# Will this change to a Trainium2 kernel pass its check?

The kernel runs 3 model parts in a row (falcon3, mt5d, qwen306) on the 8 cores of one Trainium2 chip. It is written with Tile and Bass and kept as a source tree under src/, which a build step joins into one file. The check builds it, runs it in the instruction-level simulator with the race detector on, and compares the outputs with a reference. The source before the change passes.

## The change

~~~diff
--- a/src/falcon3/down.py
+++ b/src/falcon3/down.py
@@ -30,13 +30,14 @@
             mm = matmul(k, i, j)
             if j == 7:
                 move(k, i, k.bank[i], k.P.up(mm))
+def fill(k, i):
+    k.P.wait(k.f.bank_free[i % 4])
+    for j in range(8):
+        mm = matmul(k, i, j)
+    return k.P.up(mm)
 def product(k, tiles, by_dve=False):
-    p = k.f
     for i in tiles:
-        k.P.wait(p.bank_free[i % 4])
-        for j in range(8):
-            mm = matmul(k, i, j)
-        move(k, i, k.bank[i % 4], k.P.up(mm), by_dve)
+        move(k, i, k.bank[i % 4], fill(k, i), by_dve)
 def send(k):
     k.x.scatter(k.f.part_in[0][:], k.f.part[0][:], "R p S f -> S p R f")
 def send_rest(k, lo, hi):
--- a/src/mt5d/ffn.py
+++ b/src/mt5d/ffn.py
@@ -67,21 +67,21 @@
         mm = k.pe.matmul(row[:, lo:lo + n], c.ones_f[0:n, :], p.diag[0:n, t, 0:n], start=True, stop=True, skip_group_check=True)
     k.A.wait(k.P.up(mm))
     p.r_in = k.A.up(k.act.copy(p.inv[:], row[:, 0:192]))
-def unit(k, m):
-    p = k.m
-    b = k.bank[m]
+def products(k, m):
+    p, b = k.m, k.bank[m]
     k.P.wait(p.h_in)
     for i, w in enumerate((p.gate, p.up)):
         for j in range(6):
             mm = k.pe.matmul(b[:, 192 * i:192 * i + 192], w[:, j, 128 * m:128 * m + 128], p.h[:, j, :], start=i == 0 and j == 0, stop=j == 5,
                              skip_group_check=True)
-    k.V.wait(k.P.up(mm), p.r_in)
+    return k.P.up(mm)
+def rest(k, full, banks):
+    p, acts = k.m, []
     wide = p.inv[:].unsqueeze(1).to_broadcast([128, 2, 192])
-    k.A.wait(k.V.up(k.dve.tensor_tensor(p.g[m][:], b[:, 0:384].rearrange("p (i n) -> p i n", i=2), wide, ALU.mult)))
-    return k.A.up(k.act.activation(p.act[m][:], p.g[m][:, 0, :], ACT.Gelu_apprx_tanh))
-def rest(k, banks):
-    p = k.m
-    acts = [unit(k, m) for m in range(2)]
+    for m in range(2):
+        k.V.wait(full[m], p.r_in)
+        k.A.wait(k.V.up(k.dve.tensor_tensor(p.g[m][:], k.bank[m][:, 0:384].rearrange("p (i n) -> p i n", i=2), wide, ALU.mult)))
+        acts.append(k.A.up(k.act.activation(p.act[m][:], p.g[m][:, 0, :], ACT.Gelu_apprx_tanh)))
     for m in range(2):
         k.V.wait(acts[m])
         hid = k.V.up(k.dve.tensor_tensor(p.hid[:, m, :], p.act[m][:], p.g[m][:, 1, :], ALU.mult))
--- a/src/schedule.py
+++ b/src/schedule.py
@@ -112,6 +112,7 @@
         q_load.front(k, "kv")
         q_load.values(k, 0, 2)
     m_attention.send(k, 1)
+    down.send_rest(k, 0, 192)
     with Section(k):
         k.turner.run(k, 6, (4, 5, 6))
         down.product(k, (12, 13))
@@ -121,33 +122,31 @@
     m_ffn.send_next(k)
     with Section(k):
         m_ffn.stream(k, (4, 5, 6), 0, 3)
-        m_ffn.rest(k, (4, 5, 6))
-    m_ffn.send(k)
-    down.send_rest(k, 0, 160)
+        tables(k, LN_EXP)
 def qwen306(k):
     p = k.q
     with Section(k):
-        tables(k, LN_EXP)
         q_load.rest(k)
-    with Section(k):
         q_qkv.take_x(k, 4)
-        warm(k, 7, 4)
-        q_qkv.run(k, 4, 5, 6, 3)
-        warm(k, 7, 5)
+        units = [m_ffn.products(k, 0)]
+        q_qkv.run(k, 4, 5, 6, 7)
+        units.append(m_ffn.products(k, 1))
         q_attention.scores(k, 4, 5, 6)
-        warm(k, 7, 7)
+        tiles = [(i, down.fill(k, i)) for i in (14, 15)]
         q_attention.turned(k, 4, 5, 6)
         q_attention.mixed(k, 4)
-        q_ffn.parts(k, p.wo, p.mix, 2, 2, p.part[0], p.mix_in, p.w_in["wo"])
+        q_ffn.parts(k, p.wo, p.mix, 2, 7, p.part[0], p.mix_in, p.w_in["wo"])
     q_ffn.send(k, p.sum1, p.part[0])
     with Section(k):
         k.w.hold_sent(p.part[0])
         q_load.plain(k, "down", "w_down")
-        down.product(k, (14, 15))
-    down.send_rest(k, 160, 368)
-    with Section(k):
-        m_reduce.run(k, (4, 5))
-    y1_in = m_reduce.send(k)
+        tables(k, GELU)
+        m_ffn.rest(k, units, (4, 5, 6))
+        for i, full in tiles:
+            down.move(k, i, k.bank[i % 4], full)
+        tables(k, LN_EXP)
+    m_ffn.send(k)
+    down.send_rest(k, 192, 368)
     with Section(k):
         p.x_in = q_ffn.total(k, p.sum1, 5, p.x, p.x0)
         p.norm.begin(p.x[:], "qwen306_g_m", p.x_in, p.h)
@@ -161,7 +160,9 @@
         warm(k, 7, 8)
     sum2_in = k.x.to_first(p.sum2[:], lambda r: p.sum2[:, r, :], p.part[1][:])
     with Section(k):
+        m_reduce.run(k, (4, 5))
         reduce.rows(k, (5, 6), reduce.add_up(k, 1, 1))
+    y1_in = m_reduce.send(k)
     y0_in = reduce.send(k)
     k.x.first_has(sum2_in, y1_in, y0_in)
     k.is_first = k.sp_rank == 0
~~~

## Review

The diff reorders the calls in src/schedule.py, splits m_ffn.unit and down.product, and moves the PSUM reads later. The first question is what the order of sections around the hunks is, and which banks the calls name.

~~~text
$ cat -n src/schedule.py | sed -n '95,174p'
95	        k.w.hold(p.mix_in)
96	        m_load.plain(k, "wco", "w_co")
97	        m_load.paired(k, "gate", "w_gate")
98	        m_load.paired(k, "up", "w_up")
99	        m_load.plain(k, "down", "w_down")
100	        load.down(k, 2, 4)
101	    m_attention.send(k, 0)
102	    with Section(k):
103	        k.turner.run(k, 10, (0, 1, 2, 5))
104	        down.product(k, (11,))
105	        reduce.copy(k)
106	        q_attention.zeros(k)
107	        q_qkv.gains(k)
108	    with Section(k):
109	        cross.run(k)
110	        k.w.hold(p.mix_in)
111	        q_load.front(k, "q")
112	        q_load.front(k, "kv")
113	        q_load.values(k, 0, 2)
114	    m_attention.send(k, 1)
115	    with Section(k):
116	        k.turner.run(k, 6, (4, 5, 6))
117	        down.product(k, (12, 13))
118	    with Section(k):
119	        k.w.hold(m_ffn.first(k, lambda: tables(k, GELU)))
120	        q_load.values(k, 2, 8)
121	    m_ffn.send_next(k)
122	    with Section(k):
123	        m_ffn.stream(k, (4, 5, 6), 0, 3)
124	        m_ffn.rest(k, (4, 5, 6))
125	    m_ffn.send(k)
126	    down.send_rest(k, 0, 160)
127	def qwen306(k):
128	    p = k.q
129	    with Section(k):
130	        tables(k, LN_EXP)
131	        q_load.rest(k)
132	    with Section(k):
133	        q_qkv.take_x(k, 4)
134	        warm(k, 7, 4)
135	        q_qkv.run(k, 4, 5, 6, 3)
136	        warm(k, 7, 5)
137	        q_attention.scores(k, 4, 5, 6)
138	        warm(k, 7, 7)
139	        q_attention.turned(k, 4, 5, 6)
140	        q_attention.mixed(k, 4)
141	        q_ffn.parts(k, p.wo, p.mix, 2, 2, p.part[0], p.mix_in, p.w_in["wo"])
142	    q_ffn.send(k, p.sum1, p.part[0])
143	    with Section(k):
144	        k.w.hold_sent(p.part[0])
145	        q_load.plain(k, "down", "w_down")
146	        down.product(k, (14, 15))
147	    down.send_rest(k, 160, 368)
148	    with Section(k):
149	        m_reduce.run(k, (4, 5))
150	    y1_in = m_reduce.send(k)
151	    with Section(k):
152	        p.x_in = q_ffn.total(k, p.sum1, 5, p.x, p.x0)
153	        p.norm.begin(p.x[:], "qwen306_g_m", p.x_in, p.h)
154	        warm(k, 7, 3)
155	        factor = p.norm.factors(k.bank[6])
156	        tables(k, SILU)
157	    with Section(k):
158	        hid = q_ffn.hidden(k, factor, 0)
159	    with Section(k):
160	        q_ffn.parts(k, p.down, p.hid, 3, 2, p.part[1], hid, p.w_in["down"])
161	        warm(k, 7, 8)
162	    sum2_in = k.x.to_first(p.sum2[:], lambda r: p.sum2[:, r, :], p.part[1][:])
163	    with Section(k):
164	        reduce.rows(k, (5, 6), reduce.add_up(k, 1, 1))
165	    y0_in = reduce.send(k)
166	    k.x.first_has(sum2_in, y1_in, y0_in)
167	    k.is_first = k.sp_rank == 0
168	    reduce.store(k)
169	    with Section(k):
170	        y2 = q_ffn.total(k, p.sum2, 3, p.y2T, p.x)
171	        q_ffn.rows(k, y2, (5, 6))
172	    m_reduce.store(k)
173	    q_ffn.store(k)
174	def run(tc, ins, outs):
~~~

Lines 115-165 showed the old order: products of 12 and 13 precede the mt5d FFN, and m_reduce.run took banks 4 and 5 directly after the down work. The next question is, from the diff's products and rest, which tiles and waits src/mt5d/ffn.py uses.

~~~text
$ cat -n src/mt5d/ffn.py | sed -n '1,80p'
1	from src.common import norms
2	from src.common.kernel import ACT, ALU
3	from src.common.tokens import pairs
4	from src.mt5d import out
5	from src.mt5d.config import DIM, HALVES
6	def gain(k, n):
7	    return k.c.col("mt5d_g_m").unsqueeze(3).to_broadcast([128, 3, 2, n])
8	def first(k, behind):
9	    p, c = k.m, k.c
10	    b, u, o = k.bank[1], k.bank[2], k.bank[7]
11	    split = "p (r m) n -> p r m n"
12	    k.P.wait(*p.w_in["wco"])
13	    full = k.P.up(out.product(k, out.side_by_side(b, 16), p.wco, p.mix_all[1], range(6), 0, 16))
14	    k.V.wait(full)
15	    x_in = k.V.up(k.dve.tensor_tensor(p.l_x[:], b[:, 0:96].rearrange("p (i n) -> p i n", i=6), p.x[:, :, 0:16], ALU.add))
16	    k.A.wait(x_in)
17	    sq = k.A.up(k.act.activation(p.l_sq[:], p.l_x[:], ACT.Square))
18	    k.V.wait(x_in)
19	    h = k.V.up(k.dve.tensor_tensor(p.l_h[:].rearrange(split, m=2), p.l_x[:].rearrange(split, m=2), gain(k, 16), ALU.mult))
20	    k.P.wait(sq)
21	    for i in range(6):
22	        mm = k.pe.matmul(k.bank[0][:, 0:16], c.ones[:], p.l_sq[:, i, :], start=i == 0, stop=i == 5)
23	    ready = norms.rsqrt(k, p.l_r[:], k.bank[0][:, 0:16], DIM, k.P.up(mm))
24	    behind()
25	    k.P.wait(h, *p.w_in["gate"], *p.w_in["up"])
26	    for n, w in enumerate(t[:, :, 128 * m:128 * m + 128] for t in (p.gate, p.up) for m in range(2)):
27	        for j in range(6):
28	            mm = k.pe.matmul(u[:, 16 * n:16 * n + 16], w[:, j, :], p.l_h[:, j, :], start=n == 0 and j == 0, stop=j == 5, skip_group_check=True)
29	    k.V.wait(k.P.up(mm), ready)
30	    four = "p (i n) -> p i n"
31	    r = p.l_r[:].unsqueeze(1).to_broadcast([128, 4, 16])
32	    k.A.wait(k.V.up(k.dve.tensor_tensor(p.l_g[:].rearrange(four, i=4), u[:, 0:64].rearrange(four, i=4), r, ALU.mult)))
33	    k.V.wait(k.A.up(k.act.activation(p.l_act[:], p.l_g[:, 0:32], ACT.Gelu_apprx_tanh)))
34	    hid = k.V.up(k.dve.tensor_tensor(p.l_hid[:].rearrange("p m n -> p (m n)"), p.l_act[:], p.l_g[:, 32:64], ALU.mult))
35	    k.P.wait(hid, *p.w_in["down"])
36	    for j in range(2):
37	        for i in range(6):
38	            mm = k.pe.matmul(o[:, 16 * i:16 * i + 16], p.down[:, j, pairs(i)], p.l_hid[:, j, :], start=i == 0 and j == 0, stop=j == 1,
39	                             skip_group_check=True)
40	    k.V.wait(k.P.up(mm))
41	    return k.V.up(k.dve.scalar_tensor_tensor(p.next[:], p.l_x[:], c.core[:], o[:, 0:96].rearrange("p (i n) -> p i n", i=6), ALU.mult, ALU.add))
42	def stream(k, banks, column, row):
43	    p, c, sq = k.m, k.c, []
44	    for u, bank in enumerate(banks):
45	        b, at = k.bank[bank], slice(2 * u, 2 * u + 2)
46	        k.V.wait(k.P.up(out.product(k, out.side_by_side(b, 192, 2 * u), p.wco, p.mix_all[1], (2 * u, 2 * u + 1), 0, 192)))
47	        x_in = k.V.up(k.dve.tensor_tensor(p.x[:, at, :], b[:, 0:384].rearrange("p (i n) -> p i n", i=2), p.x[:, at, :], ALU.add))
48	        k.A.wait(x_in)
49	        for m in range(2):
50	            h_in = k.act.activation(p.h[:, 2 * u + m, :], p.x[:, 2 * u + m, :], ACT.Copy, scale=c.col("mt5d_g_m")[:, u, m:m + 1])
51	        p.h_in = k.A.up(h_in)
52	        k.G.wait(x_in)
53	        sq.append(k.G.up(k.pool.tensor_tensor(p.sq[:, at, :], p.x[:, at, :], p.x[:, at, :], ALU.mult)))
54	    col, row = k.bank[column], k.bank[row]
55	    k.P.wait(*sq)
56	    for t, (lo, n) in enumerate(HALVES):
57	        for j in range(6):
58	            mm = k.pe.matmul(col[0:n, t:t + 1], p.sq[:, j, lo:lo + n], c.ones[:, 0:1], start=t == 0 and j == 0, stop=j == 5, skip_group_check=True)
59	    full = k.P.up(mm)
60	    r = [p.small[0:n, 17 + t:18 + t] for t, (_, n) in enumerate(HALVES)]
61	    ready = [norms.power(k, r[t], col[0:n, t:t + 1], DIM, full)[1] for t, (_, n) in enumerate(HALVES)]
62	    for t, (lo, n) in enumerate(HALVES):
63	        k.V.wait(ready[t])
64	        diag = k.V.up(k.dve.tensor_scalar(p.diag[0:n, t, 0:n], c.ident_f[0:n, 0:n], r[t], None, ALU.mult))
65	    k.P.wait(diag)
66	    for t, (lo, n) in enumerate(HALVES):
67	        mm = k.pe.matmul(row[:, lo:lo + n], c.ones_f[0:n, :], p.diag[0:n, t, 0:n], start=True, stop=True, skip_group_check=True)
68	    k.A.wait(k.P.up(mm))
69	    p.r_in = k.A.up(k.act.copy(p.inv[:], row[:, 0:192]))
70	def unit(k, m):
71	    p = k.m
72	    b = k.bank[m]
73	    k.P.wait(p.h_in)
74	    for i, w in enumerate((p.gate, p.up)):
75	        for j in range(6):
76	            mm = k.pe.matmul(b[:, 192 * i:192 * i + 192], w[:, j, 128 * m:128 * m + 128], p.h[:, j, :], start=i == 0 and j == 0, stop=j == 5,
77	                             skip_group_check=True)
78	    k.V.wait(k.P.up(mm), p.r_in)
79	    wide = p.inv[:].unsqueeze(1).to_broadcast([128, 2, 192])
80	    k.A.wait(k.V.up(k.dve.tensor_tensor(p.g[m][:], b[:, 0:384].rearrange("p (i n) -> p i n", i=2), wide, ALU.mult)))
~~~

From the diff's hunk in src/falcon3/down.py, the question is how matmul, move, send and send_rest wait and signal, and how bank_free is set.

~~~text
$ cat -n src/falcon3/down.py | sed -n '1,60p'
1	from src.common.tokens import pairs
2	from src.falcon3.config import DOWN, MT5
3	def move(k, i, b, full, by_dve=False):
4	    p = k.f
5	    line, copy = (k.V, k.dve.tensor_copy) if i % 2 or by_dve else (k.A, k.act.copy)
6	    line.wait(full)
7	    for at, n in ((0, 24), (24, 8)) if i >= MT5 else ((0, 24),):
8	        src = b[:, 8 * at:8 * at + 8 * n].rearrange("p (s n) -> p s n", s=8)
9	        last = copy(p.part[1][:, :, 32 * (i - MT5) + at:32 * (i - MT5) + at + n] if i >= MT5 else p.part[0][:, :, 24 * i:24 * i + 24], src)
10	    p.bank_free[i % 4] = line.up(last)
11	def matmul(k, i, j):
12	    p, n = k.f, 256 if i >= MT5 else 192
13	    part = next(g for g in range(3) if i < DOWN[g + 1])
14	    k.P.wait(p.hid_in[j], p.down_in[part][j])
15	    return k.pe.matmul(k.bank[i % 4][:, 0:n], p.down[part][:, j, pairs(i - DOWN[part])], p.hid[:, j, 0:n], start=j == 0, stop=j == 7)
16	def others(k, bank):
17	    p, b = k.f, k.bank[bank]
18	    for i in range(MT5):
19	        for j in range(8):
20	            mm = k.pe.matmul(b[:, 64 * i:64 * i + 64], p.down[0][:, j, pairs(i)], p.hid[:, j, 192:256], start=i == 0 and j == 0, stop=j == 7,
21	                             skip_group_check=True)
22	    k.A.wait(k.P.up(mm))
23	    out = p.part[1][:, :, 320:368].rearrange("p s (i n) -> p s i n", i=MT5)
24	    k.A.up(k.act.copy(out, b[:, 0:384].rearrange("p (i s n) -> p s i n", i=MT5, s=8)))
25	def first(k):
26	    p = k.f
27	    k.P.wait(*(p.bank_free[i] for i in range(4)))
28	    for j in range(8):
29	        for i in range(4):
30	            mm = matmul(k, i, j)
31	            if j == 7:
32	                move(k, i, k.bank[i], k.P.up(mm))
33	def product(k, tiles, by_dve=False):
34	    p = k.f
35	    for i in tiles:
36	        k.P.wait(p.bank_free[i % 4])
37	        for j in range(8):
38	            mm = matmul(k, i, j)
39	        move(k, i, k.bank[i % 4], k.P.up(mm), by_dve)
40	def send(k):
41	    k.x.scatter(k.f.part_in[0][:], k.f.part[0][:], "R p S f -> S p R f")
42	def send_rest(k, lo, hi):
43	    k.x.scatter(k.f.part_in[1][:, :, lo:hi], k.f.part[1][:, :, lo:hi], "R p S f -> S p R f")
~~~

In src/falcon3/down.py tile i goes to bank i % 4, and part[1] takes columns from 32*(i-MT5); scatter at line 43 slices both ends. In src/mt5d/ffn.py col is bank 0 and row is bank 3 here, and unit ends at 81. The diff moves the cut from 160 to 192: the question is which pieces of part_in src/falcon3/reduce.py reads and on what waits.

~~~text
$ cat -n src/falcon3/reduce.py | sed -n '1,60p'
1	from src.common.arena import BF16
2	from src.common.products import added
3	from src.falcon3.config import MT5, OUT
4	def add_up(k, i, bank):
5	    p, b = k.f, k.bank[bank]
6	    x1 = p.x1_own[:].rearrange("p r (m n) -> p (r m) n", m=2)
7	    if i == 0:
8	        k.V.wait(added(k, b[:, 0:144], lambda s: p.part_in[0][:, s, :], x1[:, 0:MT5, 0:24]))
9	        return k.V.up(k.dve.tensor_copy(k.m.y0[:], b[:, 0:144].rearrange("p (i n) -> p i n", n=24)))
10	    added(k, b[:, 0:320], lambda s: p.part_in[1][:, s, 0:320], x1[:, MT5:OUT, :])
11	    k.V.wait(added(k, b[:, 320:368], lambda s: p.part_in[1][:, s, 320:368], x1[:, 0:MT5, 24:32], first=False))
12	    k.dve.tensor_copy(p.y0T[:, MT5:OUT, :], b[:, 0:320].rearrange("p (i n) -> p i n", n=32))
13	    return k.V.up(k.dve.tensor_copy(p.y0T[:, 0:MT5, 24:32], b[:, 320:368].rearrange("p (i n) -> p i n", n=8)))
14	def copy(k):
15	    k.G.up(k.pool.tensor_copy(k.f.y0T[:, 0:MT5, 0:24], k.m.y0[:]))
16	def rows(k, banks, after):
17	    p, c = k.f, k.c
18	    k.P.wait(after)
19	    for h in range(2):
20	        b = k.bank[banks[h]].bitcast(BF16)
21	        for j in range(8):
22	            full = k.pe.transpose(b[0:32, 128 * j:128 * j + 128], p.y0T[:, 8 * h + j, :], c.ident[:])
23	        src = b[0:32, 0:1024].rearrange("p (c m n) -> p c m n", c=4, m=2)
24	        dst = p.y0r[:, 1024 * h:1024 * h + 1024].rearrange("p (c n m) -> p c m n", c=4, m=2)
25	        line, copy = (k.A, k.act.copy) if h else (k.V, k.dve.tensor_copy)
26	        line.wait(k.P.up(full))
27	        line.up(copy(dst, src))
28	def send(k):
29	    return k.x.to_first(k.y0_all[:, :], lambda r: k.y0_all[32 * r:32 * r + 32, :], k.f.y0r[:])
30	def store(k):
31	    by_token = lambda rows: rows.rearrange("(r j) d -> j r d", r=8)
32	    got = by_token(k.y0_all[:, :])
33	    for lo, hi, rows in ((0, 24, slice(0, 192)), (24, 32, slice(192, 256))):
34	        out = by_token(k.outs[0][rows, :])
35	        for d in range(0, 2048, 1024):
36	            k.sp.dma_start(out=out[:, :, d:d + 1024], in_=got[lo:hi, :, d:d + 1024], cond=k.is_first)
~~~

From k.x.scatter in src/falcon3/down.py, the question is where scatter is defined and where part_in is declared.

~~~text
$ grep -rnE 'def (scatter|first_has|to_first|hold|hold_sent|send|send_next|exchange|wait|up|arrived|landed)\b|part_in|\.scatter\(|mt5d_part|y1_in|\bMT5 =|DOWN =' src
src/schedule.py:150:    y1_in = m_reduce.send(k)
src/schedule.py:166:    k.x.first_has(sum2_in, y1_in, y0_in)
src/schedule.py:182:    into = (*f.mix_all, *f.x1_all, f.ssq_all, f.x1_own, *f.part_in, m.y0_all, m.r_all, *m.mix_all, m.part_in, m.next_in, q.sum1, q.sum2)
src/qwen306/ffn.py:9:def send(k, dst, src):
src/common/lines.py:5:    def up(self, ins, by=1, line=None):
src/common/lines.py:17:    def up(self, ins):
src/common/lines.py:23:    def wait(self, *marks):
src/common/stream.py:19:    def hold(self, *marks):
src/common/stream.py:21:    def hold_sent(self, tensor):
src/common/exchange.py:16:    def send(self, dst, src, late, **pattern):
src/common/exchange.py:27:    def scatter(self, dst, src, pattern):
src/common/exchange.py:29:    def to_first(self, dst, slot, src):
src/common/exchange.py:36:    def first_has(self, *arrivals):
src/mt5d/reduce.py:6:    k.V.wait(added(k, b[:, 0:144], lambda s: p.part_in[:, s, :]))
src/mt5d/reduce.py:15:def send(k):
src/mt5d/plan.py:27:        self.part_in = B.take("m_part_in", [128, 8, 144], BF16, (M_FFN, Q_OUT))
src/mt5d/attention.py:72:def send(k, n):
src/mt5d/ffn.py:101:def send_next(k):
src/mt5d/ffn.py:103:def send(k):
src/mt5d/ffn.py:104:    k.x.scatter(k.m.part_in[:], k.m.part[:].rearrange("p s i n -> p s (i n)"), "R p S f -> S p R f")
src/mt5d/qkv.py:10:def send(k):
src/falcon3/down.py:40:def send(k):
src/falcon3/down.py:41:    k.x.scatter(k.f.part_in[0][:], k.f.part[0][:], "R p S f -> S p R f")
src/falcon3/down.py:43:    k.x.scatter(k.f.part_in[1][:, :, lo:hi], k.f.part[1][:, :, lo:hi], "R p S f -> S p R f")
src/falcon3/reduce.py:8:        k.V.wait(added(k, b[:, 0:144], lambda s: p.part_in[0][:, s, :], x1[:, 0:MT5, 0:24]))
src/falcon3/reduce.py:10:    added(k, b[:, 0:320], lambda s: p.part_in[1][:, s, 0:320], x1[:, MT5:OUT, :])
src/falcon3/reduce.py:11:    k.V.wait(added(k, b[:, 320:368], lambda s: p.part_in[1][:, s, 320:368], x1[:, 0:MT5, 24:32], first=False))
src/falcon3/reduce.py:28:def send(k):
src/falcon3/config.py:5:MT5 = 6
src/falcon3/config.py:6:DOWN = (0, 6, 12, 16)
src/falcon3/plan.py:24:        self.part_in = [a.region(r, at).take(f"f_part_in{i}", [128, 8, n], BF16, live) for i, (r, at, n, live) in enumerate((
src/falcon3/attention.py:47:def send(k, t):
src/falcon3/wo.py:40:def send(k, t):
src/falcon3/wo.py:45:    k.x.scatter(k.f.x1_own[:], k.f.x1b[:], "R p S f -> S p R f")
~~~

The diff moves m_reduce.run and m_reduce.send to after q_ffn's last parts, beside reduce.rows. The question is which sum, tile and bank the mt5d reduce uses and what it waits for.

~~~text
$ cat -n src/mt5d/reduce.py | sed -n '1,50p'
1	from src.common.arena import BF16
2	from src.common.products import added
3	def run(k, banks):
4	    p, c = k.m, k.c
5	    b = k.bank[banks[0]]
6	    k.V.wait(added(k, b[:, 0:144], lambda s: p.part_in[:, s, :]))
7	    total = k.V.up(k.dve.tensor_copy(p.y1T[:], b[:, 0:144].rearrange("p (i n) -> p i n", i=6)))
8	    b = k.bank[banks[1]].bitcast(BF16)
9	    k.P.wait(total)
10	    for i in range(6):
11	        full = k.pe.transpose(b[0:24, 128 * i:128 * i + 128], p.y1T[:, i, :], c.ident[:])
12	    k.A.wait(k.P.up(full))
13	    src = b[0:24, 0:768].rearrange("p (c m n) -> p c m n", c=3, m=2)
14	    k.A.up(k.act.copy(p.y1r[:].rearrange("p (c n m) -> p c m n", c=3, m=2), src))
15	def send(k):
16	    return k.x.to_first(k.y1_all[:, :], lambda r: k.y1_all[24 * r:24 * r + 24, :], k.m.y1r[:])
17	def store(k):
18	    k.sp.dma_start(out=k.outs[1][:, :], in_=k.y1_all[:, :], cond=k.is_first)
~~~

src/mt5d/reduce.py line 14 reads the second bank, 5, on the activation engine, and rows in src/falcon3/reduce.py line 22 writes bank 5 after a wait on V alone. part_in of mt5d is declared for (M_FFN, Q_OUT). The question is where this and the gate, up, h, g tiles lie.

~~~text
$ cat -n src/mt5d/plan.py | sed -n '1,75p'
1	from src.common.arena import BF16, F32
2	from src.common.stages import F_DOWN, F_DOWN2, F_FFN, F_FFN2, F_FRONT, F_WO2, M_CO, M_CROSS, M_FFN, M_MID, M_OUT, M_QKV, M_SELF, Q_ATT, Q_FFN, Q_OUT, Q_QKV
3	class Plan:
4	    def __init__(self, a):
5	        self.w_in = {}
6	        C = a.region("C", 16)
7	        self.mem = C.take("m_mem", [128, 5, 768], BF16, (F_FRONT, F_WO2))
8	        self.memT = C.take("m_memT", [128, 6, 640], BF16, (F_FRONT, F_WO2))
9	        A = a.region("A", 0, 24)
10	        self.wo = A.take("m_wo", [128, 6, 768], BF16, (F_FFN, M_CROSS))
11	        self.wco = A.take("m_wco", [128, 6, 768], BF16, (M_QKV, M_FFN))
12	        self.x = A.take("m_x", [128, 6, 192], F32, (M_MID, Q_FFN))
13	        self.sq = a.region("A", 45.75).take("m_sq", [128, 6, 192], BF16, (M_MID, M_FFN))
14	        self.h = a.region("E", 8).take("m_h", [128, 6, 192], BF16, (M_MID, Q_FFN))
15	        D = a.region("D")
16	        for n in ("wck", "wcv", "wq", "wk", "wv", "wcq"):
17	            setattr(self, n, D.take("m_" + n, [128, 6, 128], BF16, (F_FRONT, M_CROSS)))
18	        self.ck = D.take("m_ck", [128, 640], BF16, (F_FRONT, M_CROSS))
19	        self.cv = D.take("m_cv", [128, 5, 128], BF16, (F_FRONT, M_CROSS))
20	        B = a.region("B0")
21	        self.gate = B.take("m_gate", [128, 6, 256], BF16, (F_FFN2, Q_FFN))
22	        self.up = B.take("m_up", [128, 6, 256], BF16, (F_FFN2, Q_FFN))
23	        self.down = B.take("m_down", [128, 2, 768], BF16, (F_FFN2, Q_FFN))
24	        self.y0_all = B.take("m_y0_all", [128, 8, 144], BF16, (M_QKV, M_CROSS))
25	        self.r_all = B.take("m_r_all", [128, 8, 24], F32, (M_QKV, M_FFN))
26	        self.mix_all = [t.take(f"m_mix_all{i}", [128, 8, 192], BF16, (M_SELF, M_FFN)) for i, t in enumerate((B, D))]
27	        self.part_in = B.take("m_part_in", [128, 8, 144], BF16, (M_FFN, Q_OUT))
28	        self.next_in = B.take("m_next_in", [128, 8, 96], BF16, (M_FFN, Q_QKV))
29	        self.part = B.take("m_part", [128, 8, 6, 24], BF16, (M_SELF, Q_OUT))
30	        self.next = B.take("m_next", [128, 6, 16], BF16, (M_FFN, Q_ATT))
31	        self.hid = B.take("m_hid", [128, 2, 192], BF16, (M_FFN, Q_FFN))
32	        self.l_x = B.take("m_l_x", [128, 6, 16], F32, (M_FFN, M_FFN))
33	        self.l_sq, self.l_h = (B.take("m_l_" + n, [128, 6, 16], BF16, (M_FFN, M_FFN)) for n in ("sq", "h"))
34	        self.l_r, self.l_g = (B.take("m_l_" + n, [128, w], F32, (M_FFN, M_FFN)) for n, w in (("r", 16), ("g", 64)))
35	        self.l_act = B.take("m_l_act", [128, 32], F32, (M_FFN, M_FFN))
36	        self.l_hid = B.take("m_l_hid", [128, 2, 16], BF16, (M_FFN, M_FFN))
37	        self.g = [B.take(f"m_g{i}", [128, 2, 192], F32, (M_FFN, Q_FFN)) for i in range(2)]
38	        self.act = [B.take(f"m_act{i}", [128, 192], F32, (M_FFN, Q_FFN)) for i in range(2)]
39	        S = a.region("S", 4, 4)
40	        live = (F_DOWN2, Q_FFN)
41	        self.y0 = S.take("m_y0", [128, 6, 24], BF16, live)
42	        self.ysq = S.take("m_ysq", [128, 6, 24], BF16, live)
43	        self.r = S.take("m_r", [128, 24], F32, live)
44	        self.small = S.take("m_small", [128, 24], F32, live)
45	        self.qk = S.take("m_qk", [128, 2, 192], BF16, live)
46	        self.mix = S.take("m_mix", [128, 192], BF16, live)
47	        self.inv = S.take("m_inv", [128, 192], F32, live)
48	        self.memT_in, self.cv_in = [], []
49	        S = a.region("S", 13, 8)
50	        self.vT = S.take("m_vT", [128, 192], BF16, (M_QKV, M_SELF))
51	        self.v = S.take("m_v", [128, 2, 128], BF16, (M_QKV, M_SELF))
52	        self.p = [S.take(f"m_p{g}", [128, n], BF16, (M_SELF, M_SELF)) for g, n in enumerate((128, 128, 192))]
53	        self.pT = [S.take(f"m_pT{g}", [128, n, 128], BF16, (M_SELF, M_SELF)) for g, n in enumerate((1, 1, 2))]
54	        S = a.region("S", 13, 8)
55	        self.cp = [S.take(f"m_cp{g}", [128, 640], BF16, (M_CROSS, M_CROSS)) for g in range(3)]
56	        self.cpT = [S.take(f"m_cpT{g}", [128, 5, 128], BF16, (M_CROSS, M_CROSS)) for g in range(3)]
57	        S = a.region("S", 16, 5)
58	        self.diag = S.take("m_diag", [128, 2, 128], F32, (M_FFN, M_OUT))
59	        self.y1T = S.take("m_y1T", [128, 6, 24], BF16, (M_OUT, Q_OUT))
60	        self.y1r = S.take("m_y1r", [24, 768], BF16, (M_OUT, Q_OUT))
~~~

The bank 5 hazard closes only if added, the lines or Section put an order between the activation copy and the later transposes. The question is what Line.up and Line.wait in src/common/lines.py do.

~~~text
$ grep -rnE '^.*$' src/common/lines.py
1:class Counter:
2:    def __init__(self, k, name):
3:        self.k, self.sem, self.n, self.base, self.clocks = k, k.tc.alloc_semaphore(name), 0, 0, {}
4:        k.counters.append(self)
5:    def up(self, ins, by=1, line=None):
6:        ins.then_inc(self.sem, by)
7:        self.n += by
8:        self.clocks[self.n] = dict(line.seen)
9:        return self, self.n
10:def implies(mark, other):
11:    (who, n), (c, m) = mark, other
12:    return n >= m if who is c else who.clocks[n].get(c, 0) >= m
13:class Line(Counter):
14:    def __init__(self, k, eng, name):
15:        super().__init__(k, name)
16:        self.eng, self.seen, self.name, self.open = eng, {}, name, set()
17:    def up(self, ins):
18:        mark = super().up(ins, 1, self)
19:        for touched in self.open:
20:            self.k.section.touch(mark, *touched)
21:        self.open = set()
22:        return mark
23:    def wait(self, *marks):
24:        for m in marks:
25:            if m is None:
26:                continue
27:            who, n = m
28:            if n > who.base and n > self.seen.get(who, 0):
29:                self.eng.wait_ge(who.sem, n - who.base)
30:                for c, v in (*who.clocks[n].items(), (who, n)):
31:                    self.seen[c] = max(v, self.seen.get(c, 0))
32:class Engine:
33:    def __init__(self, line):
34:        self.line = line
35:    def __getattr__(self, name):
36:        method, line = getattr(self.line.eng, name), self.line
37:        def call(*args, **kw):
38:            named = (("out" if i == 0 else "", a) for i, a in enumerate(args))
39:            for key, a in (*named, *kw.items()):
40:                if hasattr(a, "tensor"):
(74 lines in all)
~~~

The same bank 5 hazard depends on added, imported from src/common/products.py. The question is whether added waits for the activation engine before its matmuls, and what else stands in that file.

~~~text
$ grep -rnE '^.*$' src/common/products.py
1:from src.common.tokens import pairs
2:def plain(i):
3:    return slice(128 * i, 128 * i + 128)
4:def columns(k, bank, w, src, tiles, depth, tokens, how=pairs, at=0):
5:    for i in range(tiles):
6:        for j in range(depth):
7:            mm = k.pe.matmul(bank[:, at + tokens * i:at + tokens * i + tokens], w[:, j, how(i)], src[:, j, :],
8:                             start=at == 0 and i == 0 and j == 0, stop=j == depth - 1, skip_group_check=True)
9:    return k.P.up(mm)
10:def added(k, out, parts, last=None, first=True):
11:    for s in range(8):
12:        mm = k.pe.matmul(out, k.c.ident[:], parts(s), start=first and s == 0, stop=s == 7 and last is None, skip_group_check=not first)
13:    if last is not None:
14:        mm = k.pe.matmul(out, k.c.ident[:], last, start=False, stop=True, skip_group_check=not first)
15:    return k.P.up(mm)
~~~

For the new bank numbers 7 in q_qkv.run and q_ffn.parts, and for products and fills now live over the attention, the question is which banks the qwen306 files touch.

~~~text
$ grep -rnE 'bank\[|bank_free|class Section|^def (run|take_x|scores|turned|mixed|parts|warm|tables|total|hidden)|__exit__|__enter__|tile_critical' src
src/schedule.py:11:def tables(k, name):
src/schedule.py:38:        k.c.turn_cols(k, k.bank[6])
src/schedule.py:87:        k.w.hold(p.norm.factors(k.bank[5]))
src/schedule.py:155:        factor = p.norm.factors(k.bank[6])
src/schedule.py:174:def run(tc, ins, outs):
src/qwen306/attention.py:10:def scores(k, A, B, C):
src/qwen306/attention.py:12:    b, n = k.bank[C], k.bank[A]
src/qwen306/attention.py:28:def turned(k, A, B, C):
src/qwen306/attention.py:30:    t = k.bank[B].bitcast(BF16)
src/qwen306/attention.py:40:    s = k.bank[C]
src/qwen306/attention.py:43:def mixed(k, A):
src/qwen306/attention.py:46:    o = k.bank[A]
src/qwen306/ffn.py:4:def parts(k, w, src, depth, bank, out, after, loaded):
src/qwen306/ffn.py:5:    b = k.bank[bank]
src/qwen306/ffn.py:11:def total(k, parts_in, bank, out, x):
src/qwen306/ffn.py:13:    b = k.bank[bank]
src/qwen306/ffn.py:16:def hidden(k, factor, bank):
src/qwen306/ffn.py:18:    b = k.bank[bank]
src/qwen306/ffn.py:32:        b = k.bank[banks[h]].bitcast(BF16)
src/qwen306/cache.py:10:            ps = k.bank[bank].bitcast(BF16)
src/qwen306/qkv.py:5:def take_x(k, A):
src/qwen306/qkv.py:7:    b = k.bank[A]
src/qwen306/qkv.py:18:def run(k, A, B, C, D):
src/qwen306/qkv.py:21:    b, v = k.bank[B], k.bank[C]
src/qwen306/qkv.py:24:    mark = p.norm.sums(k.bank[A], column=True)
src/qwen306/qkv.py:35:    s_in = k.V.up(k.dve.tensor_scalar(p.r[:], k.bank[A][:, 0:16], scale / DIM, scale * EPS, ALU.mult, ALU.add))
src/qwen306/qkv.py:37:    k.A.wait(k.A.up(k.act.activation(p.col[:], k.bank[A][0:16, 64:65], ACT.Ln, bias=c.eps[0:16, :], scale=1.0 / DIM)))
src/qwen306/qkv.py:39:    n, r = k.bank[A], k.bank[D]
src/common/products.py:7:            mm = k.pe.matmul(bank[:, at + tokens * i:at + tokens * i + tokens], w[:, j, how(i)], src[:, j, :],
src/common/warm.py:1:def warm(k, bank, count):
src/common/warm.py:4:        mm = k.pe.matmul(k.bank[bank][:], k.c.zero[:, 0:128], k.c.zero[:], start=True, stop=True)
src/common/lines.py:44:class Section:
src/common/lines.py:47:    def __enter__(self):
src/common/lines.py:50:        self.body = self.k.tc.tile_critical(done=self.done)
src/common/lines.py:51:        self.body.__enter__()
src/common/lines.py:64:    def __exit__(self, *exc):
src/common/lines.py:74:        return self.body.__exit__(*exc)
src/common/exchange.py:14:        self.cc = self.block.__enter__()
src/common/exchange.py:42:        self.block.__exit__(None, None, None)
src/common/norms.py:17:    mm = k.P.up(k.pe.matmul(bank[:, 0:128], c.ones_f[:], diag[:, t, :], start=True, stop=True))
(126 lines in all)
~~~

added in src/common/products.py lines 10-15 has no wait, and Line.wait follows only named marks; src/mt5d/plan.py lines 14-60 declare the moved mt5d tiles through Q_FFN or Q_OUT. The question is whether Section or Engine in src/common/lines.py adds any order within one section.

~~~text
$ cat -n src/common/lines.py | sed -n '32,74p'
32	class Engine:
33	    def __init__(self, line):
34	        self.line = line
35	    def __getattr__(self, name):
36	        method, line = getattr(self.line.eng, name), self.line
37	        def call(*args, **kw):
38	            named = (("out" if i == 0 else "", a) for i, a in enumerate(args))
39	            for key, a in (*named, *kw.items()):
40	                if hasattr(a, "tensor"):
41	                    line.open.add((a.tensor.name, key in ("out", "accum_out")))
42	            return method(*args, **kw)
43	        return call
44	class Section:
45	    def __init__(self, k):
46	        self.k, self.done, self.last = k, {}, {}
47	    def __enter__(self):
48	        for c in self.k.counters:
49	            c.base = c.n
50	        self.body = self.k.tc.tile_critical(done=self.done)
51	        self.body.__enter__()
52	        self.k.section = self
53	        return self
54	    def touch(self, mark, name, writes):
55	        who, n = mark
56	        self.last.setdefault((name, writes), {})[who] = n
57	    def marks(self, name):
58	        found = dict(self.last.get((name, True), {}))
59	        if not (found and name in self.k.arena.constants):
60	            for who, n in self.last.get((name, False), {}).items():
61	                found[who] = max(n, found.get(who, 0))
62	        found = list(found.items())
63	        return [m for m in found if not any(implies(o, m) for o in found if o is not m)]
64	    def __exit__(self, *exc):
65	        if exc[0] is None:
66	            for c in self.k.counters:
67	                if c.n > c.base:
68	                    self.done[c.sem, c.n - c.base] = []
69	                assert not getattr(c, "open", None), f"{c.name}: no mark behind the uses of {c.open}"
70	            for name in dict.fromkeys(name for name, _ in self.last):
71	                for who, n in self.marks(name):
72	                    self.done.setdefault((who.sem, n - who.base), []).append(self.k.arena.tensors[name][:])
73	        self.k.section = None
74	        return self.body.__exit__(*exc)
~~~

The grep showed that scores, turned and mixed take banks from their arguments and that column sums in q_qkv.run use bank A; D is bank 7 now. The question is whether parts in src/qwen306/ffn.py writes one bank and what it waits for.

~~~text
$ cat -n src/qwen306/ffn.py | sed -n '1,30p'
1	from src.common.arena import BF16
2	from src.common.kernel import ACT, ALU
3	from src.common.products import added, columns, plain
4	def parts(k, w, src, depth, bank, out, after, loaded):
5	    b = k.bank[bank]
6	    k.P.wait(after, *loaded)
7	    k.A.wait(columns(k, b, w, src, 8, depth, 16))
8	    k.A.up(k.act.copy(out[:], b[:, 0:128]))
9	def send(k, dst, src):
10	    k.x.gather(dst[:], src[:], "R p f -> S p R f")
11	def total(k, parts_in, bank, out, x):
12	    p = k.q
13	    b = k.bank[bank]
14	    k.V.wait(added(k, b[:, 0:128], lambda s: parts_in[:, s, :]), p.x_in)
15	    return k.V.up(k.dve.tensor_tensor(out[:], b[:, 0:128].rearrange("p (i n) -> p i n", i=8), x[:], ALU.add))
16	def hidden(k, factor, bank):
17	    p = k.q
18	    b = k.bank[bank]
19	    k.P.wait(p.norm.ready, *p.w_in["gate"], *p.w_in["up"])
20	    columns(k, b, p.gate, p.h, 3, 8, 16, plain)
21	    k.V.wait(columns(k, b, p.up, p.h, 3, 8, 16, plain, at=48), factor)
22	    wide = p.r[:].unsqueeze(1).to_broadcast([128, 6, 16])
23	    scaled = k.V.up(k.dve.tensor_tensor(p.g[:].rearrange("p i (m n) -> p (i m) n", n=16), b[:, 0:96].rearrange("p (m n) -> p m n", n=16), wide, ALU.mult))
24	    k.A.wait(scaled)
25	    act = k.A.up(k.act.activation(p.act[:], p.g[:, 0, :], ACT.Silu))
26	    k.V.wait(act)
27	    return k.V.up(k.dve.tensor_tensor(p.hid[:].rearrange("p m n -> p (m n)"), p.act[:], p.g[:, 1, :], ALU.mult))
28	def rows(k, total_in, banks):
29	    p, c = k.q, k.c
30	    k.P.wait(total_in)
~~~

Section hands the tensors it touched, with their marks, to tile_critical as done, and Line.wait inside it adds no waits beyond those for the named marks (src/common/lines.py lines 23-31 and 44-74). q_ffn.parts uses one bank and waits for after and loaded. Bank 5 is therefore open between mt5d's activation copy and the falcon3 transposes. Will the check report that race?

## Verdict

1. The change moves m_reduce.run(k, (4, 5)) into the section of reduce.rows(k, (5, 6), ...). Both use bank 5. Before, separate sections held them, with tile_critical and its done marks between (src/common/lines.py 44-74).
2. In src/mt5d/reduce.py, lines 9-11 transpose into bank 5, line 12 makes A wait for P, and line 14 copies bank 5 rows 0:24, columns 0:768, on A. Its mark is dropped.
3. P goes on: added has no wait (src/common/products.py 10-15), V copies y0T, and P waits for that V mark alone (src/falcon3/reduce.py 18). V has waited for P marks alone here. Line 22 with h=0 then writes bank 5 rows 0:32, columns 0:1024. Nothing orders this write after A's read, and Engine adds no wait (lines 32-43). This should fire as a data race.
4. The cut at 192 fits: tile i=11 ends at column 32*(11-6)+32 = 192, and its product stands in an earlier section (schedule 104).
5. Lifetimes: gate, up, down, h, hid, g, act and inv run to Q_FFN, part, part_in, y1T and y1r to Q_OUT (src/mt5d/plan.py 14-60). Whether Q_FFN tiles could overlap them was not read; open, likely harmless.
6. Banks 0-3 hold products and fills while attention is given 4, 5, 6 and 7. The bodies of q_qkv.run and the attention were not read in full; open, with little weight.

Forecast: data race.

## The check

~~~text
tile_stack_falcon3_mt5d_qwen306.py: 41 modules, 1856 lines
E   concourse.bass_interp.WorkerRaceCondition: Worker process crashed during simulation: 1 (exit code 1), 2 (exit code 1), 3 (exit code 1), 4 (exit code 1), 5 (exit code 1), 7 (exit code 1), 8 (exit code 1)
E   Worker 1 raised bass_rust.PsumBankConflict: PSUM bank conflict (core 0): PE WRITE(bank5) and the earlier Activation READ(bank5) both use PSUM bank 5, partitions 0-31, and nothing orders them: the earlier instruction is Activation instruction #145 and engine PE is only synchronized with Activation instructions through #143. Two engines may not access one 2048-byte PSUM bank within the same 32-partition quadrant at the same time, reads included and whether or not their bytes overlap (here partitions 0-23 on Activation and 0-31 on PE): the bank is one single-ported RAM per partition and the hardware does not arbitrate. On trn2 the NEFF runs to completion and NRT reports TRAINIUM_NC_ERROR_TYPE_PSUM_COLLISION (NRT_EXEC_COMPLETED_WITH_ERR, code 1004), a colliding read can return corrupted data and a colliding Activation or DVE write is mostly dropped; measured for every pairing of a PE write, an Activation read or write and a DVE read or write in one block, clean across quadrants and across banks. Order the two with a semaphore wait, or put them on different banks. (neuron-cc's schedul
E   Prior Instruction I-3378 : ACT TensorCopy wait:S[act]>=109 out=[dt.bfloat16@timed_kernel/m_y1r_236_set:[[768, 24], [256, 3], [1, 2], [2, 128]]] in=[dt.bfloat16@bank5_set:[[1024, 24], [1, 768]]]  update:S[act]++1 layer=timed_kernel
E   Current Instruction I-3401 :  PE Matmult wait:S[dve]>=159 out=[dt.bfloat16@bank5_set:[[1024, 32], [1, 128]]] in=[dt.bfloat16@timed_kernel/c_ident_96_set:[[128, 128], [1, 128]], dt.bfloat16@timed_kernel/f_y0T_173_set:[[512, 128], [1, 32]]] start_tensor_calc=True stop_tensor_calc=True is_transpose=True tile_size=(128, 32) tile_position=(0, 0)  layer=timed_kernel
E   Prior READ AP: PhysicalAccessPattern(ap=[[1024, 24], [1, 768]], offset=0, dtype=dt.bfloat16, dynamic_ap_info=None, memref='bank5', memsetref='bank5_set', shape_register=None, bass_ap=None)
E   Current WRITE AP: PhysicalAccessPattern(ap=[[1024, 32], [1, 128]], offset=0, dtype=dt.bfloat16, dynamic_ap_info=None, memref='bank5', memsetref='bank5_set', shape_register=None, bass_ap=None)
E   Prior Instruction Traceback:
E     File "test_sim_stack_falcon3_mt5d_qwen306.py", line 1161, in test_tile_stack_falcon3_mt5d_qwen306
E       _rtest()
E     File "test_sim_stack_falcon3_mt5d_qwen306.py", line 867, in test_tile_stack_falcon3_mt5d_qwen306
E       _ret = tile_stack_falcon3_mt5d_qwen306_kernel(tc, ins, outs)
E     File "src/main.py:6, in tile_stack_falcon3_mt5d_qwen306_kernel
E       schedule__run(tc, ins, outs)
E     File "src/schedule.py:188, in schedule__run
E       schedule__qwen306(k)
E     File "src/schedule.py:163, in schedule__qwen306
E       mt5d_reduce__run(k, (4, 5))
E     File "src/mt5d/reduce.py:14, in mt5d_reduce__run
E       k.A.up(k.act.copy(p.y1r[:].rearrange("p (c n m) -> p c m n", c=3, m=2), src))
E     File "src/common/lines.py:42, in call
E       return method(*args, **kw)
E   Current Instruction Traceback:
E     File "test_sim_stack_falcon3_mt5d_qwen306.py", line 1161, in test_tile_stack_falcon3_mt5d_qwen306
E       _rtest()
E     File "test_sim_stack_falcon3_mt5d_qwen306.py", line 867, in test_tile_stack_falcon3_mt5d_qwen306
E       _ret = tile_stack_falcon3_mt5d_qwen306_kernel(tc, ins, outs)
E     File "src/main.py:6, in tile_stack_falcon3_mt5d_qwen306_kernel
E       schedule__run(tc, ins, outs)
E     File "src/schedule.py:188, in schedule__run
E       schedule__qwen306(k)
E     File "src/schedule.py:164, in schedule__qwen306
E       falcon3_reduce__rows(k, (5, 6), falcon3_reduce__add_up(k, 1, 1))
E     File "src/falcon3/reduce.py:22, in falcon3_reduce__rows
E       full = k.pe.transpose(b[0:32, 128 * j:128 * j + 128], p.y0T[:, 8 * h + j, :], c.ident[:])
E     File "src/common/lines.py:42, in call
E       return method(*args, **kw)
E   (The other workers' errors are in this exception's `raised`, and on stderr.)
1 failed
~~~

## Finding the cause

The check reported the bank 5 conflict between src/mt5d/reduce.py line 14 and src/falcon3/reduce.py line 22, so the race question is answered. The section uses banks 4 and 5, 5 and 6, and 1. Does a second mt5d bank outside these, bank 7, let the check pass?

The message names a PSUM bank conflict on bank 5: the Activation copy into m_y1r (src/mt5d/reduce.py line 14) and the PE transpose of f_y0T (src/falcon3/reduce.py line 22). The change put m_reduce.run(k, (4, 5)) at line 163 of src/schedule.py, into the section of reduce.rows(k, (5, 6), ...) at line 164. The mt5d transposes fill bank 5 and the Activation engine copies it out. PE does not wait for that copy: added has no wait, and rows waits at line 18 for the V mark of add_up, which follows PE marks and no Activation mark from line 14. PE is synchronized with Activation through instruction 143, and the copy is instruction 145. Before the change, section borders separated the two uses of bank 5.

~~~diff
--- a/src/schedule.py
+++ b/src/schedule.py
@@ -160,7 +160,7 @@
         warm(k, 7, 8)
     sum2_in = k.x.to_first(p.sum2[:], lambda r: p.sum2[:, r, :], p.part[1][:])
     with Section(k):
-        m_reduce.run(k, (4, 5))
+        m_reduce.run(k, (4, 7))
         reduce.rows(k, (5, 6), reduce.add_up(k, 1, 1))
     y1_in = m_reduce.send(k)
     y0_in = reduce.send(k)
~~~

The mt5d transposes go to bank 7, which the other two calls of this section do not take (1, 5 and 6), and the earlier uses of bank 7 lie in earlier sections. The reported conflict should go away with no added wait. The check likely passes, unless a later section hides a further fault.

~~~text
tile_stack_falcon3_mt5d_qwen306.py: 41 modules, 1856 lines
Relative error of output 0 in the simulator: 4.505e-03
Relative error of output 1 in the simulator: 7.476e-03
Relative error of output 2 in the simulator: 7.299e-03
1 passed
~~~

## Why

The change puts m_reduce.run(k, (4, 5)) into the section of reduce.rows(k, (5, 6), ...) in src/schedule.py. Line 14 of src/mt5d/reduce.py copies bank 5 into y1r on the Activation engine, and line 22 of src/falcon3/reduce.py then has PE transpose y0T into bank 5. PE waits at line 18 for the V mark of add_up, which does not cover that copy. The check raised PsumBankConflict: PE was synchronized with Activation through instruction 143, while the copy is instruction 145. With banks (4, 7) in that call as the single edit, the check passed. In these runs, the mt5d copy and the falcon3 transposes failed on one bank in one section where PE did not wait for the copy, and held in separate sections or with the mt5d use on bank 7.

Read before the verdict: src/schedule.py:95-174, src/mt5d/ffn.py:1-80, src/falcon3/down.py:1-60, src/falcon3/reduce.py:1-60, src/mt5d/reduce.py:1-50, src/mt5d/plan.py:1-75, src/common/lines.py:32-74, src/qwen306/ffn.py:1-30.
